# Will this change to a Trainium2 kernel pass its check?

The kernel runs 3 model parts in a row (bertl, mixerl, mpt1b) on the 8 cores of one Trainium2 chip. It is written with Tile and Bass and kept as a source tree under src/, which a build step joins into one file. The check builds it, runs it in the instruction-level simulator with the race detector on, and compares the outputs with a reference. The source before the change passes.

## The change

~~~diff
--- a/src/common/mlp.py
+++ b/src/common/mlp.py
@@ -28,17 +28,21 @@
     out = hid[:, m].rearrange("p g t -> p (g t)").rearrange("p (j r q) -> p r j q", r=8, q=q)
     b = cols[:, col + m : col + m + 1] if cols is not None else 0.0
     return s.act.mark(k.nc.scalar.activation(out=out, in_=bank.rearrange("p (r j q) -> p r j q", r=8, q=q), func=ACT.Gelu_apprx_tanh, bias=b))
-def ups(k, w, x, hid, cols, col, pairs):
-    a = k.a
+def ups(k, w, x, hid, cols, col, pair):
     n = 8 * x.shape[3]
+    per = 512 // n
+    pair = k.a.pairs[pair]
     with Section(k, "ups") as s:
-        for m in range(hid.shape[1]):
-            pair = a.pairs[pairs[m // 2]]
-            full = s.pe.mark(_sum(k, pair[:, m % 2, :n], w, [x], m, 0, x.shape[2]))
-            e = _gelu(k, pair[:, m % 2, :n], full, hid, m, cols, col, 16)
-            s.ends(e, pair) if m % 2 else None
+        for first in range(0, hid.shape[1], per):
+            ms = range(first, min(first + per, hid.shape[1]))
+            parts = [pair[:, first // per, i * n : i * n + n] for i in range(len(ms))]
+            for m, part in zip(ms, parts):
+                mm = _sum(k, part, w, [x], m, 0, x.shape[2])
+            full = s.pe.mark(mm)
+            for m, part in zip(ms, parts):
+                e = _gelu(k, part, full, hid, m, cols, col, 16)
         s.ends(full, w, x)
-        s.ends(e, hid, cols)
+        s.ends(e, pair, hid, cols)
 def up(k, w, x, hid, m, cols, col, wm=None, begun=None, q=16):
     a = k.a
     xs = x if isinstance(x, list) else [x]
--- a/src/schedule.py
+++ b/src/schedule.py
@@ -89,7 +89,7 @@
             down(k, "wd", f"hidA{c}", at, f"part{j}", drips)
             send_part(k, link, f"rp{j}", f"part{j}", early if j < 4 else None)
         for c in range(2):
-            mlp.ups(k, a["wu"], a[f"allxA{c}"], a[f"hidA{c}"], a["cols0"], bertl.COL["b_up"], (2 * c, 2 * c + 1))
+            mlp.ups(k, a["wu"], a[f"allxA{c}"], a[f"hidA{c}"], a["cols0"], bertl.COL["b_up"], c)
             k.stream.drip(1)
         part(0, 1)
         outproj.project_b(k)
@@ -108,7 +108,7 @@
         units(3, range(4))
         secondnorm.add_kept(k)
         part(5)
-        for tiles, drips in (([0, 1, 2, 3], 0), ([4], 0), ([5], 5)):
+        for tiles, drips in (([0, 1, 2, 3], 0), ([4], 0), ([5], 6)):
             secondnorm.add_up(k, "A", tiles)
             k.stream.drip(drips)
         secondnorm.second_norm(k, "A")
@@ -119,7 +119,7 @@
         for i in range(2):
             for m in range(4):
                 up(k, "wu", f"allxB{i}", f"hidB{i}", m, "bertl")
-        down(k, "wd", "hidB0", 0, "part6", drips=1)
+        down(k, "wd", "hidB0", 0, "part6")
         gain.fold(k, "cwu", "cols1", mixerl.COL["g_c0"], mixerl.COL["b_c0"], mixerl.COL["b_c0up"], 0)
         tokenmix.mix(k)
         link.scatter(a["ot"][:], a["o2"][:], "R (S q) j c -> S (j q) (R c)", hold=True, S=8, q=16)
@@ -131,8 +131,6 @@
         down(k, "wd", "hidB0", 1, "part7")
         channelnorm.norm(k)
         k.stream.drip(4)
-        for j in (6, 7):
-            send_part(k, link, f"rp{j}", f"part{j}", behind)
         down(k, "wd", "hidB1", 0, "part8")
         warm(k, 4, 0)
         channelnorm.flip(k)
@@ -141,8 +139,6 @@
         channelnorm.keep(k)
         down(k, "wd", "hidB1", 1, "part9")
         warm(k, 4, 0)
-        for j in (8, 9):
-            send_part(k, link, f"rp{j}", f"part{j}", behind)
         early = link.group(3)
         folds = iter(range(16))
         def unit(name, n_folds, drips=0):
@@ -165,6 +161,8 @@
             unit((2, m), 1)
         for j in range(1, 4):
             unit(j, 1)
+        for j in range(6, 10):
+            send_part(k, link, f"rp{j}", f"part{j}", behind)
         finish.add_kept(k)
         unit((3, 0), 0)
         finish.add_first(k)
~~~

## Review

The diff moves send_part for parts 6 to 9, moves drips, and changes the bank pairs used by mlp.ups. How are part, send_part and early defined in src/schedule.py?

~~~text
$ cat -n src/schedule.py | sed -n '30,109p'
30	        bertl_loads.head(k)
31	        rows.table(k, 4)
32	        consts.matrices(k)
33	        bertl_loads.value_bias(k)
34	        consts.other_heads(k)
35	        mixerl_loads.rows(k)
36	        bertl_loads.rest(k)
37	        bertl_loads.vectors(k, "vecs1", mixerl.VECS)
38	        mixerl_loads.weights(k)
39	        rows.broadcast(k, *("r_" + n for n, _ in (*bertl_loads.ROWS, *mixerl_loads.ROWS)))
40	        bertl_loads.own_rows(k)
41	        mixerl_loads.later(k)
42	        for part in ((0, 1), (0, 0), (1, 0), (1, 1)):
43	            mpt1b_loads.up(k, *part)
44	        mpt1b_loads.down(k)
45	        first_link(k)
46	        second_link(k)
47	        third_link(k)
48	        fourth_link(k)
49	def up(k, w, x, hid, m, layer, drips=0):
50	    cols, col = ("cols0", bertl.COL["b_up"]) if layer == "bertl" else ("cols1", mixerl.COL["b_c0up"])
51	    mlp.up(k, k.a[w], k.a[x], k.a[hid], m, k.a[cols], col)
52	    k.stream.drip(drips)
53	def down(k, w, hid, j, part, drips=0):
54	    mlp.down(k, k.a[w], k.a[hid], j, k.a[part])
55	    k.stream.drip(drips)
56	def send_part(k, link, dst, src, group=None):
57	    link.scatter(k.a[dst][:], k.a[src][:], "R (S q) n -> S (R q) n", group=group, S=8)
58	def rows_out(k, link, i, first, last, src):
59	    output.gather_rows(link, k.every[i][128 * first : 128 * last, :], src)
60	def store_tiles(k, i, first, last):
61	    out, src = (t[128 * first : 128 * last, :].rearrange("(a e) c -> e a c", e=16) for t in (k.outs[i], k.every[i]))
62	    output.store(k, out, src)
63	def first_link(k):
64	    a = k.a
65	    with Link(k, "attention", 5, [a[n][:] for n in ("recvA", "recvB", *(f"allxA{c}" for c in range(3)))]) as link:
66	        group_a(k)
67	        k.pid = k.nc.sync.partition_id()
68	        k.pid_both = k.nc.partition_id([EngineType.SP, EngineType.Activation])
69	        link.scatter(a["recvA"][:], a["mixA"][:], "R p S t -> S p R t")
70	        k.stream.drip(10)
71	        residual.start_a(k)
72	        group_b(k)
73	        for c in range(3):
74	            link.gather(a[f"allxA{c}"][:], a[f"x1TA{c}"][:], "R p k t -> S p R k t")
75	        link.scatter(a["recvB"][:], a["mixB"][:], "R p S t -> S p R t")
76	        k.nc.scalar.preload_act_table_set("gelu_apprx_tanh_and_others")
77	        residual.biases(k)
78	        residual.keep(k, "A")
79	def second_link(k):
80	    a = k.a
81	    outs = [a[n][:] for n in ("allxA3", "allxB0", "allxB1", *(f"rp{j}" for j in range(6)), "ht", "ot")]
82	    with Link(k, "tokens", 10, [*outs, k.every[0][0:768, :]]) as link:
83	        def units(c, ms, drips=0):
84	            for m in ms:
85	                up(k, "wu", f"allxA{c}", f"hidA{c}", m, "bertl", drips)
86	        early = link.group(4)
87	        def part(j, drips=0):
88	            c, at = layout.chunk(j, bertl.CHUNKS)
89	            down(k, "wd", f"hidA{c}", at, f"part{j}", drips)
90	            send_part(k, link, f"rp{j}", f"part{j}", early if j < 4 else None)
91	        for c in range(2):
92	            mlp.ups(k, a["wu"], a[f"allxA{c}"], a[f"hidA{c}"], a["cols0"], bertl.COL["b_up"], (2 * c, 2 * c + 1))
93	            k.stream.drip(1)
94	        part(0, 1)
95	        outproj.project_b(k)
96	        k.stream.drip(2)
97	        part(1, 1)
98	        units(2, (0, 1), 1)
99	        outproj.flip_b(k)
100	        for name in ("A3", "B0", "B1"):
101	            link.gather(a["allx" + name][:], a["x1T" + name][:], "R p k t -> S p R k t")
102	        consts.columns(k, "vecs1", "cols1", 6)
103	        consts.selectors(k)
104	        residual.keep(k, "B")
105	        units(2, (2, 3))
106	        for j in range(2, 5):
107	            part(j)
108	        units(3, range(4))
109	        secondnorm.add_kept(k)
~~~

part and send_part go through Link.scatter with a group, and Link takes a count (10 for tokens) and a list of outs; behind is not yet seen. What is behind, which Link holds rp6 to rp9, and what runs between old and new places of the sends in src/schedule.py below line 109?

~~~text
$ cat -n src/schedule.py | sed -n '110,189p'
110	        part(5)
111	        for tiles, drips in (([0, 1, 2, 3], 0), ([4], 0), ([5], 5)):
112	            secondnorm.add_up(k, "A", tiles)
113	            k.stream.drip(drips)
114	        secondnorm.second_norm(k, "A")
115	        tokennorm.norm(k)
116	        link.scatter(a["ht"][:], a["h"][:], "R (j q) (S c) -> S (R q) j c", hold=True, S=8, q=16)
117	        for j in (0, 3):
118	            rows_out(k, link, 0, j, j + 3, a["y0A"][16 * j : 16 * j + 48])
119	        for i in range(2):
120	            for m in range(4):
121	                up(k, "wu", f"allxB{i}", f"hidB{i}", m, "bertl")
122	        down(k, "wd", "hidB0", 0, "part6", drips=1)
123	        gain.fold(k, "cwu", "cols1", mixerl.COL["g_c0"], mixerl.COL["b_c0"], mixerl.COL["b_c0up"], 0)
124	        tokenmix.mix(k)
125	        link.scatter(a["ot"][:], a["o2"][:], "R (S q) j c -> S (j q) (R c)", hold=True, S=8, q=16)
126	def third_link(k):
127	    a = k.a
128	    outs = (*(f"alln{c}" for c in range(4)), *(f"mrp{j}" for j in range(6)), *(f"rp{j}" for j in range(6, 10)), "palln0", "palln1")
129	    with Link(k, "channels", 11, [*(a[n][:] for n in outs), k.every[1][0:512, :]]) as link:
130	        behind = link.group(4)
131	        down(k, "wd", "hidB0", 1, "part7")
132	        channelnorm.norm(k)
133	        k.stream.drip(4)
134	        for j in (6, 7):
135	            send_part(k, link, f"rp{j}", f"part{j}", behind)
136	        down(k, "wd", "hidB1", 0, "part8")
137	        warm(k, 4, 0)
138	        channelnorm.flip(k)
139	        for c in range(4):
140	            link.gather(a[f"alln{c}"][:], a[f"n1T{c}"][:], "R p k t -> S p R k t")
141	        channelnorm.keep(k)
142	        down(k, "wd", "hidB1", 1, "part9")
143	        warm(k, 4, 0)
144	        for j in (8, 9):
145	            send_part(k, link, f"rp{j}", f"part{j}", behind)
146	        early = link.group(3)
147	        folds = iter(range(16))
148	        def unit(name, n_folds, drips=0):
149	            if isinstance(name, tuple):
150	                up(k, "cwu", f"alln{name[0]}", f"mhid{name[0]}", name[1], "mixerl", drips)
151	            else:
152	                c, at = layout.chunk(name)
153	                down(k, "cwd", f"mhid{c}", at, f"mpart{name}", drips)
154	                if name < 4:
155	                    send_part(k, link, f"mrp{name}", f"mpart{name}", early if name < 3 else None)
156	            for _ in range(n_folds):
157	                fold.fold(k, next(folds))
158	        for m in range(4):
159	            unit((0, m), 1)
160	        unit((1, 0), 1)
161	        unit(0, 1)
162	        for m in range(1, 4):
163	            unit((1, m), 1)
164	        for m in range(4):
165	            unit((2, m), 1)
166	        for j in range(1, 4):
167	            unit(j, 1)
168	        finish.add_kept(k)
169	        unit((3, 0), 0)
170	        finish.add_first(k)
171	        finish.finish_first(k, lambda *sums: norm.norm(k, *sums))
172	        k.stream.drip(2)
173	        for m in range(1, 4):
174	            unit((3, m), 0)
175	        norm.flip(k)
176	        for h in range(2):
177	            link.gather(a[f"palln{h}"][:], a[f"pnT{h}"][:], "R p k t -> S p R k t")
178	        rows_out(k, link, 1, 0, 4, a["y1"][0:64])
179	        last = link.group(2)
180	        for j in (4, 5):
181	            unit(j, 0)
182	            send_part(k, link, f"mrp{j}", f"mpart{j}", last)
183	        k.stream.drip(6)
184	        for j in range(0, 6, 2):
185	            store_tiles(k, 0, j, j + 2)
186	        mpt1b_finish.odd_rows(k)
187	        secondnorm.add_up(k, "B", [6, 7, 8, 9])
188	        secondnorm.second_norm(k, "B")
189	def fourth_link(k):
~~~

behind is link.group(4) in the channels Link, opened at line 129; rp6 to rp9 are outs of that Link, and the late sends now follow sends of mrp0 to mrp3. Where in src are the part and rp tiles placed, and who else names them or the banks in pairs?

~~~text
$ grep -rnE 'part\{|"part|rp\{|"rp|pairs|def (drip|group|scatter|gather|hold)\b' src
src/mpt1b/norm.py:17:            bank = a.pairs[2][:, half, :256]
src/mpt1b/norm.py:28:            s.ends(e, a.pairs[2])
src/mpt1b/plan.py:21:    PLAN[f"prp{_i}"] = (100864 + _at, (128, _w), BF, 5, 5)
src/mpt1b/plan.py:22:    PLAN[f"ppart{_i}"] = (109056 + _at, (128, _w), BF, 5, 5)
src/mpt1b/finish.py:15:        bank, prps = a.bank(i)[:, :128], [a[f"prp{j}"] for j in pieces]
src/mpt1b/finish.py:25:        s.ends(e, a["odd"], a.pairs[i // 2])
src/bertl/secondnorm.py:13:                mm = nc.tensor.matmul(a.pairs[SUMS][:rows, n, :], lhsT=pick[:80, :rows], rhs=kept(k, g)[:, n * 512 : (n + 1) * 512], start=g == "A", stop=False)
src/bertl/secondnorm.py:14:        s.ends(s.pe.mark(mm), a.pairs[SUMS], a["ident"], a["sel5"], *(a[ROWS[g][1]] for g in "AB"))
src/bertl/secondnorm.py:20:            bank = a.pairs[SUMS][:rows, n, :]
src/bertl/secondnorm.py:22:                rhs = a[f"rp{j}"][:, n * 512 : (n + 1) * 512]
src/bertl/secondnorm.py:25:        s.ends(m, a.pairs[SUMS], a["sel"], *(a[f"rp{j}"] for j in js))
src/bertl/secondnorm.py:30:    x, t, ln, y0 = a.pairs[SUMS][:rows], a[sn][:rows], a[f"ln{2 + i}"], a["y0" + g]
src/bertl/secondnorm.py:40:            s.ends(m, a.pairs[SUMS])
src/bertl/secondnorm.py:46:        s.ends(m, a.pairs[SUMS]) if g == "A" else None
src/bertl/probs.py:24:            mm = nc.tensor.matmul(a.pairs[i][:, h, cols], lhsT=a[f"k{h}"][:, 128 * key : 128 * key + 128], rhs=a[f"q{h}"][:, queries], start=True, stop=True)
src/bertl/probs.py:27:    e = s.act.mark(nc.scalar.activation(out=a[f"p{slot}"][:, :, :w], in_=a.pairs[i][:, :, :w], func=ACT.Exp, scale=0.125))
src/bertl/plan.py:4:    "part": (4384, (128, 10, 2, 2), F32, 0, 1),
src/bertl/plan.py:56:    PLAN[f"part{_j}"] = (109056 + 2048 * _j, (128, 1024), BF, 2, 3)
src/bertl/plan.py:57:    PLAN[f"rp{_j}"] = (121344 + 2048 * _j, (128, 1024), BF, 1, 3)
src/bertl/plan.py:59:    PLAN[f"part{6 + _j}"] = (43008 + 2048 * _j, (128, 1024), BF, 3, 4)
src/bertl/plan.py:60:    PLAN[f"rp{6 + _j}"] = (100864 + 2048 * _j, (128, 1024), BF, 4, 4)
src/bertl/outproj.py:11:        bank = a.pairs[pair][:rows, n, :]
src/bertl/outproj.py:22:    x, marks = [a.pairs[pair][:rows, n, :] for n in range(2)], []
src/bertl/outproj.py:36:    s.ends(last if g == "A" else m, a.pairs[pair])
src/bertl/outproj.py:48:            s.ends(m, a.pairs[pair])
src/bertl/attention.py:49:    k.max_pairs, k.turn_banks = (0, 2), (2, 3)
src/bertl/attention.py:87:                s.ends(mark, a.pairs[bank // 2])
src/bertl/scores.py:8:        c = k.max_pairs[0]
src/bertl/scores.py:9:        k.max_pairs = (*k.max_pairs[1:], c)
src/bertl/scores.py:10:        pair = a.pairs[c]
src/bertl/scores.py:21:            out, src = a["part"][:, 5 * b + i0 + i, :, 0], pair[:]
src/bertl/scores.py:23:            out, src = a["part"][:, tiles, :, 1].rearrange("p t h -> p h t"), pair[:, :, : n * 128].rearrange("p h (t r) -> p h t r", t=n)
src/bertl/scores.py:29:    s.dve.wait(s.dve.mark(nc.vector.tensor_reduce(out=neg, in_=a["part"][:, tiles], axis=AX.X, op=ALU.max, negate=True)))
src/bertl/scores.py:32:    s.ends(low, *(a[name] for name in ("nm", "part", "neg")))
src/bertl/residual.py:15:                mm = nc.tensor.matmul(a.pairs[pair][:rows, n, :], lhsT=a["ident"][:rows, :rows], rhs=a[x][:rows, n * 512 : (n + 1) * 512], start=i == 0, stop=False)
src/bertl/residual.py:16:        s.ends(s.pe.mark(mm), a["xoA"], a["r_bo"], a["ident"], a.pairs[pair])
src/schedule.py:81:    outs = [a[n][:] for n in ("allxA3", "allxB0", "allxB1", *(f"rp{j}" for j in range(6)), "ht", "ot")]
src/schedule.py:89:            down(k, "wd", f"hidA{c}", at, f"part{j}", drips)
src/schedule.py:90:            send_part(k, link, f"rp{j}", f"part{j}", early if j < 4 else None)
src/schedule.py:122:        down(k, "wd", "hidB0", 0, "part6", drips=1)
(89 lines in all)
~~~

The grep (part of 89 lines) places part6 to part9 from 43008 and rp6 to rp9 from 100864 in src/bertl/plan.py, and prp pieces also at 100864 with other phases. Which other tiles in this plan share these bytes, in which phases, and where do hidA0, hidA1 and wu lie?

~~~text
$ cat -n src/bertl/plan.py | sed -n '1,75p'
1	from src.bertl.config import CHUNKS
2	from src.common.ctx import BF, F32
3	PLAN = {
4	    "part": (4384, (128, 10, 2, 2), F32, 0, 1),
5	    "bv": (4544, (128, 128), BF, 0, 0),
6	    "neg": (4800, (128, 10, 2), F32, 0, 0),
7	    "wo": (34816, (128, 8, 1024), BF, 0, 2),
8	    "wu": (51200, (128, 8, 512), BF, 0, 3),
9	    "wd": (59392, (128, 4, 1024), BF, 0, 3),
10	    "recvA": (86016, (128, 8, 80), BF, 0, 1),
11	    "recvB": (87296, (128, 8, 80), BF, 0, 2),
12	    "y0B": (86016, (64, 1024), BF, 4, 5),
13	    "xT0": (129536, (128, 8, 640), BF, 0, 0),
14	    "xT1": (139776, (128, 8, 640), BF, 0, 0),
15	    "s": (133632, (128, 1024), F32, 1, 3),
16	    "t": (137728, (128, 1024), F32, 1, 3),
17	    "s2": (141824, (128, 1024), F32, 1, 4),
18	    "t2": (170496, (128, 1024), F32, 2, 4),
19	    "wq": (150016, (128, 8, 128), BF, 0, 0),
20	    "wk": (152064, (128, 8, 128), BF, 0, 0),
21	    "wv": (154112, (128, 8, 128), BF, 0, 0),
22	    "q0": (156160, (128, 1280), BF, 0, 1),
23	    "q1": (158720, (128, 1280), BF, 0, 1),
24	    "k0": (161280, (128, 1280), BF, 0, 1),
25	    "k1": (163840, (128, 1280), BF, 0, 1),
26	    "v": (168960, (128, 10, 256), BF, 0, 1),
27	    "nm": (174080, (128, 10, 128), BF, 0, 1),
28	    "mixA": (176640, (128, 8, 80), BF, 0, 1),
29	    "mixB": (177920, (128, 8, 80), BF, 0, 1),
30	    "xbB": (187904, (80, 1024), F32, 0, 2),
31	    "xoA": (202240, (80, 1024), BF, 0, 1),
32	    "xoB": (204288, (80, 1024), BF, 0, 1),
33	    "nrmB": (192000, (80, 1024), BF, 1, 2),
34	    "nrmA": (196096, (80, 1024), BF, 1, 2),
35	    "r_bab": (198144, (96, 1024), F32, 0, 2),
36	    "y0A": (209408, (96, 1024), BF, 2, 4),
37	}
38	for _i, _n in enumerate(("bo", "ga", "ba", "gm", "bm", "bd")):
39	    PLAN["r_" + _n] = (67584 + 2048 * _i, (96, 1024), BF, 0, 4 if _n in ("gm", "bm") else 2)
40	for _i, (_a, _b) in enumerate(CHUNKS):
41	    PLAN[f"x1TA{_i}"] = (206336 + 256 * _a, (128, 8, 16 * (_b - _a)), BF, 1, 1) if _a < 5 else (178176, (128, 8, 16), BF, 2, 2)
42	    PLAN[f"allxA{_i}"] = (88576 + 2048 * _a, (128, 8, 8, 16 * (_b - _a)), BF, 0, 2)
43	    PLAN[f"hidA{_i}"] = (203264 + 1024 * _a, (128, 4, _b - _a, 128), BF, 2, 2)
44	for _i in range(2):
45	    PLAN[f"x1TB{_i}"] = (202240 + 512 * _i, (128, 8, 32), BF, 2, 2)
46	    PLAN[f"allxB{_i}"] = (100864 + 4096 * _i, (128, 8, 8, 32), BF, 0, 3)
47	    PLAN[f"hidB{_i}"] = (38912 + 2048 * _i, (128, 4, 2, 128), BF, 3, 3)
48	for _i in range(4):
49	    PLAN[f"p{_i}"] = (109056 + 2048 * _i, (128, 2, 512), BF, 1, 1)
50	for _i, _n in enumerate(("ls", "rec")):
51	    PLAN[_n] = (117248 + 2048 * _i, (128, 512), F32, 1, 1)
52	    PLAN[_n + "1"] = (166400 + 1024 * _i, (128, 256), F32, 1, 1)
53	for _j in range(10):
54	    PLAN[f"x{_j}"] = (109056 + 2048 * _j, (128, 1024), BF, 0, 0)
55	for _j in range(6):
56	    PLAN[f"part{_j}"] = (109056 + 2048 * _j, (128, 1024), BF, 2, 3)
57	    PLAN[f"rp{_j}"] = (121344 + 2048 * _j, (128, 1024), BF, 1, 3)
58	for _j in range(4):
59	    PLAN[f"part{6 + _j}"] = (43008 + 2048 * _j, (128, 1024), BF, 3, 4)
60	    PLAN[f"rp{6 + _j}"] = (100864 + 2048 * _j, (128, 1024), BF, 4, 4)
~~~

The grep (part of 89 lines) left the definitions of the stream and Link calls unprinted. Where in src are the classes Link and Stream and the functions group, scatter, gather, drip and ends defined?

~~~text
$ grep -rnE '^class |def (drip|group|scatter|gather|ends|start|mark|wait|_sum|__enter__|__exit__|bank)\b|pairs *=|drip\(' src
src/bertl/scores.py:9:        k.max_pairs = (*k.max_pairs[1:], c)
src/schedule.py:52:    k.stream.drip(drips)
src/schedule.py:55:    k.stream.drip(drips)
src/schedule.py:70:        k.stream.drip(10)
src/schedule.py:93:            k.stream.drip(1)
src/schedule.py:96:        k.stream.drip(2)
src/schedule.py:113:            k.stream.drip(drips)
src/schedule.py:133:        k.stream.drip(4)
src/schedule.py:172:        k.stream.drip(2)
src/schedule.py:183:        k.stream.drip(6)
src/common/section.py:1:class Line:
src/common/section.py:4:    def mark(self, inst):
src/common/section.py:9:    def wait(self, *marks):
src/common/section.py:18:class Sems:
src/common/section.py:26:class Section:
src/common/section.py:29:    def __enter__(self):
src/common/section.py:40:    def ends(self, mark, *tensors):
src/common/section.py:48:    def __exit__(self, *exc):
src/common/ctx.py:8:class Ctx:
src/common/arena.py:26:class Arena:
src/common/arena.py:30:        self.pairs = [nc.alloc_psum_tensor(f"pair{i}", [128, 2, 512], F32) for i in range(4)]
src/common/arena.py:38:    def bank(self, i):
src/common/stream.py:2:class Stream:
src/common/stream.py:61:    def drip(self, n=1):
src/common/mlp.py:13:def _sum(k, bank, w, xs, wm, first, n):
src/common/exchange.py:2:class Link:
src/common/exchange.py:6:    def __enter__(self):
src/common/exchange.py:10:    def __exit__(self, *exc):
src/common/exchange.py:13:    def group(self, n):
src/common/exchange.py:24:    def scatter(self, out, in_, pattern, hold=False, group=None, **sizes):
src/common/exchange.py:26:    def gather(self, out, in_, pattern, hold=False, group=None, **sizes):
src/common/exchange.py:28:class Group:
src/build.py:43:class Module:
~~~

src/bertl/plan.py puts part6 to part9 in phases 3 to 4 from 43008, wu and wd end at phase 3, hidB at 38912 and rp6 to rp9 are phase 4. The greps name src/common/exchange.py as home of Link. How do Link, group and scatter count their semaphores?

~~~text
$ cat -n src/common/exchange.py | sed -n '1,75p'
1	from src.common import layout
2	class Link:
3	    def __init__(self, k, name, sends, outs):
4	        self.k, self.name, self.n = k, name, 0
5	        self.guard = k.tc.collective(replica_groups=layout.GROUPS, shared_outs=outs, sems=sends)
6	    def __enter__(self):
7	        self.cc = self.guard.__enter__()
8	        self.k.link = self
9	        return self
10	    def __exit__(self, *exc):
11	        assert exc[0] or self.n == len(self.cc.sems), (self.name, self.n)
12	        return self.guard.__exit__(*exc)
13	    def group(self, n):
14	        self.n += 1
15	        return Group(self.cc.sems[self.n - 1], n)
16	    def _send(self, out, in_, hold, group, **word):
17	        group = group or self.group(1)
18	        inc = self.cc.remote_dma_broadcast_einops(out, in_, remote_sem=group.sem, **word)
19	        if group.add(inc, [out]) and hold is not None:
20	            self.cc.wait_inc(group.sem, group.total, acquire=group.outs, block_collective=hold)
21	        return group
22	    def landed(self, group):
23	        self.cc.wait_inc(group.sem, group.total, acquire=group.outs, block_collective=True)
24	    def scatter(self, out, in_, pattern, hold=False, group=None, **sizes):
25	        return self._send(out, in_, hold, group, rearrange=pattern, sizes=sizes or None)
26	    def gather(self, out, in_, pattern, hold=False, group=None, **sizes):
27	        return self._send(out, in_, hold, group, repeat=pattern, sizes=sizes or None)
28	class Group:
29	    def __init__(self, sem, n):
30	        self.sem, self.left, self.total, self.outs = sem, n, 0, []
31	    def add(self, inc, outs):
32	        self.left -= 1
33	        self.total += inc
34	        self.outs += outs
35	        return self.left == 0
~~~

The same greps name src/common/stream.py as home of drip; drips change by one from line 122 of src/schedule.py to line 111. What does each drip issue, and what does it wait for?

~~~text
$ cat -n src/common/stream.py | sed -n '1,75p'
1	RING = 8
2	class Stream:
3	    def __init__(self, k):
4	        self.k, self.n, self.waiting = k, 0, []
5	        self.ring, self.turn_of_ring = [k.tc.alloc_semaphore(f"load_{i}") for i in range(RING)], 0
6	        self.softs = 0
7	        self.gate_sem, self.gates = k.tc.alloc_semaphore("gate"), 0
8	    def _next(self, n=1):
9	        at = self.turn_of_ring
10	        self.turn_of_ring += n
11	        return [(at + i) % RING for i in range(n)]
12	    def _soft(self):
13	        self.softs += 1
14	        return self.k.tc.alloc_semaphore(f"load_soft{self.softs}")
15	    def _section(self, done):
16	        self.n += 1
17	        return self.k.tc.tile_critical(name=f"load{self.n}", done=done)
18	    def load(self, tensor, parts, queue=None):
19	        sem = self._soft() if queue is self.k.nc.gpsimd else self.ring[self._next()[0]]
20	        with self._section({(sem, 16 * len(parts)): [tensor[:]]}):
21	            for out, src in parts:
22	                (queue or self.k.nc.sync).dma_start(out=out, in_=src).then_inc(sem, 16)
23	    def indirect(self, tensors, start):
24	        sem = self._soft()
25	        with self._section({(sem, 16): [t[:] for t in tensors]}):
26	            start().then_inc(sem, 16)
27	    def rows(self, pairs):
28	        sem = self.ring[self._next()[0]]
29	        with self._section({(sem, 16 * len(pairs)): [t[:] for t, _ in pairs]}):
30	            for tensor, src in pairs:
31	                self.k.nc.sync.dma_start(out=tensor[0:1, :], in_=src[:].unsqueeze(0)).then_inc(sem, 16)
32	    def _pieces(self, tensor, src):
33	        kt, m = tensor.shape[1], tensor.shape[2]
34	        rows = src[:, :].rearrange("(k p) m -> p k m", p=128)
35	        step = max(1, 1024 // m)
36	        return [(tensor, tensor[:, i : i + step, :], rows[:, i : i + step, :]) for i in range(0, kt, step)]
37	    def _load(self, pieces, gate=False):
38	        k, sems, counts, done = self.k, self.ring, [0] * RING, {}
39	        with self._section(done):
40	            if gate:
41	                self._gate()
42	            for r, (tensor, out, src) in zip(self._next(len(pieces)), pieces):
43	                if counts[r]:
44	                    k.nc.sync.wait_ge(sems[r], counts[r])
45	                k.nc.sync.dma_start(out=out, in_=src).then_inc(sems[r], 16)
46	                counts[r] += 16
47	                done.setdefault((sems[r], counts[r]), []).append(tensor[:])
48	    def weight(self, tensor, src, when=None):
49	        (when or self.now)(self._pieces(tensor, src))
50	    def _gate(self):
51	        self.gates += 1
52	        self.k.nc.tensor.nop().then_inc(self.gate_sem, 1)
53	        self.k.nc.sync.wait_ge(self.gate_sem, self.gates)
54	    def turn(self):
55	        with self._section({}):
56	            self._gate()
57	    def now(self, pieces):
58	        self._load(list(pieces))
59	    def later(self, pieces):
60	        self.waiting += pieces
61	    def drip(self, n=1):
62	        if n and self.waiting:
63	            self._load(self.waiting[:n], True)
64	            del self.waiting[:n]
~~~

Each drip issues the next n waiting pieces on the sync queue behind a gate on the tensor engine; for a group, cc.wait_inc is called once, after its last send, unless hold is None. By lines 70 to 111 of src/schedule.py 10+1+1+1+2+1+2+5 = 23 or 24 pieces are asked for. Which tiles of src/mpt1b/plan.py, named by the pairs grep, do those pieces fill, and what lies at 43008 or 100864?

~~~text
$ cat -n src/mpt1b/plan.py | sed -n '1,40p'
1	from src.common.ctx import BF, F32
2	from src.mpt1b.config import PARTS, PIECES
3	PLAN = {
4	    "odd": (6144, (128, 2, 128), BF, 4, 5),
5	    "fold0": (137728, (128, 512), F32, 4, 4),
6	    "fold1": (139776, (128, 512), F32, 4, 4),
7	    "phid": (96768, (128, 8, 2, 128), BF, 5, 5),
8	    "pn": (117248, (96, 1024), BF, 5, 5),
9	}
10	for _n, _at, _first in (("00", 145920, 1), ("01", 179200, 1), ("10", 154112, 2), ("11", 162304, 2)):
11	    for _i in range(4):
12	        PLAN[f"pwu{_n}.{_i}"] = (_at + 2048 * _i, (128, 2, 512), BF, _first, 5)
13	for _i, (_at, _first) in enumerate(((187904, 4), (198144, 3), (51200, 4), (59392, 4))):
14	    for _j in range(4):
15	        PLAN[f"pwd{_i}.{_j}"] = (_at + 2048 * _j, (128, 2, 512), BF, _first, 5)
16	for _i in range(2):
17	    PLAN[f"palln{_i}"] = (127488 + 2048 * _i, (128, 8, 4, 32), BF, 4, 5)
18	    PLAN[f"pnT{_i}"] = (119296 + 256 * _i, (128, 4, 32), BF, 5, 5)
19	for _i, (_, _, _c0, _w) in enumerate(PIECES):
20	    _at = 1024 * (_i - (_c0 > 0)) + 2 * _c0
21	    PLAN[f"prp{_i}"] = (100864 + _at, (128, _w), BF, 5, 5)
22	    PLAN[f"ppart{_i}"] = (109056 + _at, (128, _w), BF, 5, 5)
23	_at = 10240
24	for _j, (_n, _pieces, _) in enumerate(PARTS):
25	    _w = sum(PIECES[_i][3] for _i in _pieces)
26	    PLAN["all_y2" + _n] = (_at, (128, _w), BF, 5, 5)
27	    PLAN["y2" + _n] = (67584 + 256 * _j, (128, 128), BF, 5, 5)
28	    _at += 2 * _w
~~~

The order of the waiting pieces comes from the calls at lines 41 to 44 of src/schedule.py. Which load calls fill that list, and which other plan entries place tiles below 110000?

~~~text
$ grep -rnE 'stream\.(later|weight|turn)|_pieces\(|mixerl/plan|CHUNKS =|^    "[a-zA-Z0-9_]+": \(|^    PLAN\[|def chunk|def later|def up\b|def down\b' src
src/mpt1b/plan.py:4:    "odd": (6144, (128, 2, 128), BF, 4, 5),
src/mpt1b/plan.py:5:    "fold0": (137728, (128, 512), F32, 4, 4),
src/mpt1b/plan.py:6:    "fold1": (139776, (128, 512), F32, 4, 4),
src/mpt1b/plan.py:7:    "phid": (96768, (128, 8, 2, 128), BF, 5, 5),
src/mpt1b/plan.py:8:    "pn": (117248, (96, 1024), BF, 5, 5),
src/mpt1b/plan.py:17:    PLAN[f"palln{_i}"] = (127488 + 2048 * _i, (128, 8, 4, 32), BF, 4, 5)
src/mpt1b/plan.py:18:    PLAN[f"pnT{_i}"] = (119296 + 256 * _i, (128, 4, 32), BF, 5, 5)
src/mpt1b/plan.py:21:    PLAN[f"prp{_i}"] = (100864 + _at, (128, _w), BF, 5, 5)
src/mpt1b/plan.py:22:    PLAN[f"ppart{_i}"] = (109056 + _at, (128, _w), BF, 5, 5)
src/mpt1b/plan.py:26:    PLAN["all_y2" + _n] = (_at, (128, _w), BF, 5, 5)
src/mpt1b/plan.py:27:    PLAN["y2" + _n] = (67584 + 256 * _j, (128, 128), BF, 5, 5)
src/mpt1b/loads.py:7:def up(k, h, i):
src/mpt1b/loads.py:8:    k.stream.later(_up(k, h, i))
src/mpt1b/loads.py:9:def down(k):
src/mpt1b/loads.py:11:        k.stream.later(_block(k, f"pwd{i}", k.ins["mpt1b_w_down"], 0, 512 * i))
src/bertl/config.py:5:CHUNKS = ((0, 1), (1, 3), (3, 5), (5, 6))
src/bertl/probs.py:4:CHUNKS = (
src/bertl/plan.py:4:    "part": (4384, (128, 10, 2, 2), F32, 0, 1),
src/bertl/plan.py:5:    "bv": (4544, (128, 128), BF, 0, 0),
src/bertl/plan.py:6:    "neg": (4800, (128, 10, 2), F32, 0, 0),
src/bertl/plan.py:7:    "wo": (34816, (128, 8, 1024), BF, 0, 2),
src/bertl/plan.py:8:    "wu": (51200, (128, 8, 512), BF, 0, 3),
src/bertl/plan.py:9:    "wd": (59392, (128, 4, 1024), BF, 0, 3),
src/bertl/plan.py:10:    "recvA": (86016, (128, 8, 80), BF, 0, 1),
src/bertl/plan.py:11:    "recvB": (87296, (128, 8, 80), BF, 0, 2),
src/bertl/plan.py:12:    "y0B": (86016, (64, 1024), BF, 4, 5),
src/bertl/plan.py:13:    "xT0": (129536, (128, 8, 640), BF, 0, 0),
src/bertl/plan.py:14:    "xT1": (139776, (128, 8, 640), BF, 0, 0),
src/bertl/plan.py:15:    "s": (133632, (128, 1024), F32, 1, 3),
src/bertl/plan.py:16:    "t": (137728, (128, 1024), F32, 1, 3),
src/bertl/plan.py:17:    "s2": (141824, (128, 1024), F32, 1, 4),
src/bertl/plan.py:18:    "t2": (170496, (128, 1024), F32, 2, 4),
src/bertl/plan.py:19:    "wq": (150016, (128, 8, 128), BF, 0, 0),
src/bertl/plan.py:20:    "wk": (152064, (128, 8, 128), BF, 0, 0),
src/bertl/plan.py:21:    "wv": (154112, (128, 8, 128), BF, 0, 0),
src/bertl/plan.py:22:    "q0": (156160, (128, 1280), BF, 0, 1),
src/bertl/plan.py:23:    "q1": (158720, (128, 1280), BF, 0, 1),
src/bertl/plan.py:24:    "k0": (161280, (128, 1280), BF, 0, 1),
src/bertl/plan.py:25:    "k1": (163840, (128, 1280), BF, 0, 1),
src/bertl/plan.py:26:    "v": (168960, (128, 10, 256), BF, 0, 1),
(114 lines in all)
~~~

src/mpt1b/loads.py:8 and 11 append one block per up part and per pwd tile set, with pwd0, pwd2 and pwd3 at phase 4 and pwd1 at 3; mixerl's share was cut off. Which pieces precede, and which mixerl tiles share 43008 to 67584, 100864 to 109056 or 187904 to 206336?

~~~text
$ grep -rnE '^    "[a-zA-Z0-9_]+": \(|PLAN\[|^for .*(:|,)$|    for _|later|_pieces' src/mixerl
src/mixerl/plan.py:4:    "wtu": (6144, (128, 6, 512), BF, 0, 3),
src/mixerl/plan.py:5:    "wtd": (12288, (128, 4, 768), BF, 0, 3),
src/mixerl/plan.py:6:    "cwu": (18432, (128, 8, 512), BF, 0, 4),
src/mixerl/plan.py:7:    "cwd": (26624, (128, 4, 1024), BF, 0, 4),
src/mixerl/plan.py:8:    "r_gt": (79872, (96, 1024), BF, 0, 4),
src/mixerl/plan.py:9:    "r_bt": (81920, (96, 1024), BF, 0, 4),
src/mixerl/plan.py:10:    "r_bcd": (83968, (96, 1024), BF, 0, 4),
src/mixerl/plan.py:11:    "ht": (4544, (128, 6, 128), BF, 1, 3),
src/mixerl/plan.py:12:    "ot": (194048, (96, 1024), BF, 1, 3),
src/mixerl/plan.py:13:    "x1m": (174592, (96, 1024), F32, 3, 4),
src/mixerl/plan.py:14:    "h": (187904, (96, 1024), BF, 3, 3),
src/mixerl/plan.py:15:    "h1": (189952, (128, 4, 128), BF, 3, 3),
src/mixerl/plan.py:16:    "o2": (190976, (128, 6, 128), BF, 3, 3),
src/mixerl/plan.py:17:    "n1": (196096, (96, 1024), BF, 3, 3),
src/mixerl/plan.py:18:    "y1": (196096, (96, 1024), BF, 4, 5),
src/mixerl/plan.py:19:    "kept": (34816, (64, 2, 1024), BF, 4, 4),
src/mixerl/plan.py:21:for _i, (_a, _b) in enumerate(CHUNKS):
src/mixerl/plan.py:22:    PLAN[f"n1T{_i}"] = (206848 + 256 * _a, (128, 8, 16 * (_b - _a)), BF, 3, 4)
src/mixerl/plan.py:23:    PLAN[f"alln{_i}"] = (88576 + 2048 * _a, (128, 8, 8, 16 * (_b - _a)), BF, 3, 4)
src/mixerl/plan.py:24:    PLAN[f"mhid{_i}"] = (109056 + 1024 * _a, (128, 4, _b - _a, 128), BF, 4, 4)
src/mixerl/plan.py:25:for _j, _at in enumerate((67584, 69632, 71680, 77824, 133632, 135680)):
src/mixerl/plan.py:26:    PLAN[f"mpart{_j}"] = (115200 + 2048 * _j, (128, 1024), BF, 4, 4)
src/mixerl/plan.py:27:    PLAN[f"mrp{_j}"] = (_at, (128, 1024), BF, 4, 4)
src/mixerl/loads.py:7:def later(k):
src/mixerl/loads.py:8:    k.stream.weight(k.a["cwd"], k.ins["mixerl_w_c0down"], k.stream.later)
~~~

mixerl loads put only cwd into the waiting list; cwd has 4 pieces (step 1 of 4). Then four up blocks stand at 5 to 20, so piece 24, which now moves from line 122 to line 113, is the last of the first pwd block and piece 25 the first of the second, if each block has 4 pieces. Does src/mpt1b/loads.py confirm four per block, and in what order does down take the blocks?

~~~text
$ cat -n src/mpt1b/loads.py | sed -n '1,40p'
1	def _block(k, name, src, row, col):
2	    for i, w in enumerate(k.a.pieces(name, 4)):
3	        r = row + 256 * i
4	        yield w, w[:], src[r : r + 256, col : col + 512].rearrange("(k p) m -> p k m", p=128)
5	def _up(k, h, i):
6	    return _block(k, f"pwu{h}{i}", k.ins["mpt1b_w_up"], 1024 * i, 512 * h)
7	def up(k, h, i):
8	    k.stream.later(_up(k, h, i))
9	def down(k):
10	    for i in (1, 2, 0, 3):
11	        k.stream.later(_block(k, f"pwd{i}", k.ins["mpt1b_w_down"], 0, 512 * i))
~~~

It does: four pieces per block, order 1, 2, 0, 3. So 4 + 16 + 4 = 24 precede, and piece 25 is pwd2.0 at 51200, the first 2048 bytes of wu (51200, 8192 bytes), which line 121 of src/schedule.py still reads. Does the arena give shared bytes through a release wait, unordered, or by refusal, and when?

~~~text
$ cat -n src/common/arena.py | sed -n '1,70p'
1	from src.common.ctx import BF, F32, I32
2	BASE = 16512
3	SIZE = 212800
4	BYTES = {BF: 2, F32: 4, I32: 4}
5	def plan_of(layers):
6	    plan = {}
7	    for rows in layers:
8	        for name, row in rows.items():
9	            assert name not in plan, name
10	            plan[name] = row
11	    return plan
12	def check(plan):
13	    spans = []
14	    for name, (off, shape, dt, first, last) in plan.items():
15	        size = BYTES[dt]
16	        for n in shape[1:]:
17	            size *= n
18	        assert off % 32 == 0 and off + size <= SIZE, (name, off, size)
19	        spans.append((off, off + size, first, last, name))
20	    spans.sort()
21	    for i, (lo, hi, first, last, name) in enumerate(spans):
22	        for lo2, hi2, first2, last2, name2 in spans[i + 1 :]:
23	            if lo2 >= hi:
24	                break
25	            assert last < first2 or last2 < first, f"{name} [{lo}, {hi}) and {name2} [{lo2}, {hi2}) share bytes in one phase"
26	class Arena:
27	    def __init__(self, nc, plan):
28	        check(plan)
29	        self.nc, self.plan, self.placed = nc, plan, {}
30	        self.pairs = [nc.alloc_psum_tensor(f"pair{i}", [128, 2, 512], F32) for i in range(4)]
31	    def __getitem__(self, name):
32	        if name not in self.placed:
33	            off, shape, dt, _, _ = self.plan[name]
34	            self.placed[name] = self.nc.alloc_sbuf_tensor_at(name, list(shape), dt, offset=BASE + off)
35	        return self.placed[name]
36	    def pieces(self, name, n):
37	        return [self[f"{name}.{i}"] for i in range(n)]
38	    def bank(self, i):
39	        return self.pairs[i // 2][:, i % 2, :]
~~~

src/common/arena.py has no release wait: lines 31 to 35 place each tensor at its fixed offset, and lines 21 to 25 compare phases of the plan alone, so they do not see a drip that runs early. How the libraries report a stale read was not read. Remaining open: section ordering and the collective queue. What does the check report for pwd2.0 loaded over wu before line 121?

## Verdict

1. The change packs the ups sums into one pair, sends part6 to part9 later, and moves one drip from line 122 to line 113 of src/schedule.py.
2. PSUM: CHUNKS gives widths 1 and 2, so n is 128 or 256 and per is 4 or 2. Four blocks fit one pair, and none crosses a bank. The order from Section was not read: open, likely harmless.
3. Sends: part6 to part9 (43008 to 51200, phases 3 to 4) meet no printed tile of phase 4; rp6 to rp9 are read at line 187, after the new place. The group still has four sends. The collective queue was not read: open.
4. Drip: the waiting list holds cwd (4 pieces), four up blocks (16), then pwd1, pwd2, pwd0, pwd3. Drips before line 113 total 10+2+1+2+1+2 = 18: 10 (70), 2 (93), 1 (94), 2 (96), 1 (97), 2 (98) = 18, and part issues its drip through down at line 55.
5. With 5 at line 113 the old count is 23 and line 122 takes piece 24, pwd1.3. With 6, piece 24 moves up. Line 133 then takes pieces 25 to 28, pwd2, after line 121's reads of wu.
6. Piece 24, pwd1.3, lies at 204288 to 206336, phases 3 to 5. hidA3 starts at 203264+5120 = 208384, but hidA1 and hidA2 (204288 to 208384) are last read before line 113 by part(1) to part(4). x1TB ends at 203264. No overlap fires.

Forecast: passes.

## The check

~~~text
tile_stack_bertl_mixerl_mpt1b.py: 41 modules, 1621 lines
Relative error of output 0 in the simulator: 3.483e-03
Relative error of output 1 in the simulator: 5.167e-03
Relative error of output 2 in the simulator: 5.878e-03
1 passed
~~~

## What the pass rests on

The check passed, so the moved drip is safe, as piece 24 stays pwd1.3 and pwd2.0 stays behind line 121. The next break would load pwd2.0 one drip earlier, over wu. Where does the library hold the check on conflicting bytes, or a build-time check that two fixed tensors overlap?

~~~text
$ grep -rnE 'potentially conflicting|def alloc_sbuf_tensor_at|overlap' lib/concourse
(library or docs, not printed)
~~~

The break moves one drip only from line 133 to line 113's loop, in src/schedule.py. Does the check then report that the up sums of line 121 read bytes of pwd2.0?

The count of 6 drips after tile 5 is what keeps pwd2.0 behind line 121. Earlier drips take 18 pieces, so 6 end at piece 24, pwd1.3. Piece 25 is pwd2.0 at 51200, the first 2048 bytes of wu. With 7 drips its load stands before the up sums of allxB0 and allxB1, which still read wu there. Line 133 then drips 3, so that all later pieces keep their place. The up sums should read bytes last written through pwd2.0.

~~~diff
--- a/src/schedule.py
+++ b/src/schedule.py
@@ -108,7 +108,7 @@
         units(3, range(4))
         secondnorm.add_kept(k)
         part(5)
-        for tiles, drips in (([0, 1, 2, 3], 0), ([4], 0), ([5], 6)):
+        for tiles, drips in (([0, 1, 2, 3], 0), ([4], 0), ([5], 7)):
             secondnorm.add_up(k, "A", tiles)
             k.stream.drip(drips)
         secondnorm.second_norm(k, "A")
@@ -130,7 +130,7 @@
         behind = link.group(4)
         down(k, "wd", "hidB0", 1, "part7")
         channelnorm.norm(k)
-        k.stream.drip(4)
+        k.stream.drip(3)
         down(k, "wd", "hidB1", 0, "part8")
         warm(k, 4, 0)
         channelnorm.flip(k)
~~~

A bad read is likely: a matmul of mlp.up should read wu and the check should say potentially conflicting with pwd2.0. The race detector likely stays silent, since the accesses are likely ordered by address.

~~~text
tile_stack_bertl_mixerl_mpt1b.py: 41 modules, 1621 lines
E   concourse.bass_interp.WorkerFailure: Worker process crashed during simulation: 1 (exit code 1), 2 (exit code 1), 3 (exit code 1), 4 (exit code 1), 5 (exit code 1), 6 (exit code 1), 7 (exit code 1), 8 (exit code 1)
E   Worker 1 raised RuntimeError: Attempt to read data for sbuf tensor timed_kernel/wu_277 (id: 42) accessed memory that's potentially conflicting with
E     - timed_kernel/pwd2.0_407 (debug: Some(OpDebugInfo(OpDebugInfoData { op_name: None, tensorizer_id: None, filename: Some("tile_stack_bertl_mixerl_mpt1b.py"), lineno: Some(641), bass_funcname: Some("common_arena__Arena.__getitem__"), kernel_name: Some("test_tile_stack_bertl_mixerl_mpt1b:timed_kernel"), 
E    [len(self.mem_ids) = 235]
E   caused by RuntimeError: in instruction I-1909: OpDebugInfo(OpDebugInfoData { op_name: None, tensorizer_id: None, filename: Some("tile_stack_bertl_mixerl_mpt1b.py"), lineno: Some(935), bass_funcname: Some("common_mlp___sum"), kernel_name: Some("test_tile_stack_bertl_mixerl_mpt1b:timed_kernel"), 
E   (The other workers' errors are in this exception's `raised`, and on stderr.)
1 failed
~~~

## Why

In src/schedule.py the drips before the loop at line 111 take 18 pieces, so the 6 in the loop end at piece 24, pwd1.3. Piece 25, pwd2.0, starts at offset 51200 like wu, and the next drip, at line 133, stands after the up sums of line 121, the last printed reads of wu. With 7 in the loop and 3 at line 133, worker 1 reported that a matmul of _sum read wu bytes potentially conflicting with pwd2.0. That bears out the place of this load; the runs do not isolate the shared PSUM pair in mlp.ups or the later sends of part6 to part9. In these runs, placing the load of pwd2.0 before line 121's reads of wu failed, and placing it after them held.

Read before the verdict: src/schedule.py:30-109, src/schedule.py:110-189, src/bertl/plan.py:1-75, src/common/exchange.py:1-75, src/common/stream.py:1-75, src/mpt1b/plan.py:1-40, src/mpt1b/loads.py:1-40, src/common/arena.py:1-70.
